# Will this change to a Trainium2 kernel pass its check?

The kernel runs 3 model parts in a row (electra, cnx2, lstm) on the 8 cores of one Trainium2 chip. It is written with Tile and Bass and kept as a source tree under src/, which a build step joins into one file. The check builds it, runs it in the instruction-level simulator with the race detector on, and compares the outputs with a reference. The source before the change passes.

## The change

~~~diff
--- a/src/cnx2/load.py
+++ b/src/cnx2/load.py
@@ -7,11 +7,10 @@
     return vectors.column(env, "c_chan", CHANNEL, f"cnx2_{name}", kind)
 def hid(env, name):
     return vectors.column(env, "c_hid", HID, f"cnx2_{name}")
-def loads(env):
-    out = vectors.loads(env, "c_chan", CHANNEL) + vectors.loads(env, "c_hid", HID)
-    for b in "01":
-        out.append((env.tile(f"c_up_{b}")[:], env.ins[f"cnx2_w_up{b}"][:, :].rearrange("(k p) c -> p k c", p=128)))
-        out.append((env.tile(f"c_down_{b}")[:], env.ins[f"cnx2_w_down{b}"][:, :].rearrange("(k p) c -> p k c", p=128)))
+def loads(env, b):
+    out = vectors.loads(env, "c_chan", CHANNEL) + vectors.loads(env, "c_hid", HID) if b == 0 else []
+    for name, weight in (("c_up", "w_up"), ("c_down", "w_down")):
+        out.append((env.tile(f"{name}_{b}")[:], env.ins[f"cnx2_{weight}{b}"][:, :].rearrange("(k p) c -> p k c", p=128)))
     return out
 def edges(env):
     nc, x, mask = env.nc, env.tile("c_x"), env.tile("c_mask")
@@ -19,26 +18,27 @@
         nc.gpsimd.memset(tile[..., :HALO], 0.0)
         nc.gpsimd.memset(tile[..., HALO + POS :], 0.0)
     nc.gpsimd.memset(mask[:, HALO : HALO + POS], 1.0)
-def prepare(env, b):
-    nc, bls = env.nc, env.tile("c_bls")
-    if b == 0:
-        vectors.turn(env, "c_chan", BANKS["prepare"])
-        vectors.turn(env, "c_hid", BANKS["prepare"])
+def prepare_vectors(env):
+    vectors.turn(env, "c_chan", BANKS["prepare"])
+    vectors.turn(env, "c_hid", BANKS["prepare"])
+    for b in range(2):
+        env.nc.vector.tensor_tensor(env.tile("c_bls")[:, :, b], chan(env, f"b_down{b}"), chan(env, f"ls{b}"), ALU.mult)
+def diagonals(env, b):
+    taps, diag = chan(env, f"taps{b}", "bf"), env.tile(f"c_diag_{b}")
+    ident = env.tile("ident")[:].unsqueeze(1).broadcast_to([128, TAPS, 128])
+    for c in range(CT):
+        env.nc.gpsimd.tensor_tensor(diag[:, c * TAPS : (c + 1) * TAPS, :], ident, spread(taps[:, c, :], 2, 128), ALU.mult)
         yield
-    nc.vector.tensor_tensor(bls[:, :, b], chan(env, f"b_down{b}"), chan(env, f"ls{b}"), ALU.mult)
-    taps, diag = chan(env, f"taps{b}", "bf"), env.tile(f"c_diag_{b}")
-    for c in range(CT):
-        ident = env.tile("ident")[:].unsqueeze(1).broadcast_to([128, TAPS, 128])
-        nc.vector.tensor_tensor(diag[:, c * TAPS : (c + 1) * TAPS, :], ident, spread(taps[:, c, :], 2, 128), ALU.mult)
-        yield
+def prepare_bias(env, b):
     vectors.add_through(env, hid(env, f"b_up{b}"), env.tile(f"c_up_{b}"), chan(env, f"b_a{b}", "bf"), BANKS["prepare"])
     yield
 def window(env):
-    nc, x, win, res = env.nc, env.tile("c_x"), env.tile("c_win_0"), env.tile("c_res_0")
+    nc, x, win = env.nc, env.tile("c_x"), env.tile("c_win_0")
     at = bass.ds(env.ranks["vector"] * OWN, WIN)
     nc.vector.tensor_copy(win[:, 0:4, :], x[:, :, at])
     nc.vector.tensor_copy(win[:, 4:6, :], win[:, 0:2, :])
-    yield
+def residual(env):
+    nc, win, res, at = env.nc, env.tile("c_win_0"), env.tile("c_res_0"), bass.ds(env.ranks["vector"] * OWN, WIN)
     nc.vector.tensor_tensor(res[:], win[:], spread(env.tile("c_bls")[:, :, 0], 2, WIN), ALU.add)
     nc.vector.tensor_tensor(res[:], res[:], env.tile("c_mask")[:, at].unsqueeze(1).broadcast_to([128, CT, WIN]), ALU.mult)
 
--- a/src/common/env.py
+++ b/src/common/env.py
@@ -18,6 +18,7 @@
     exchange: Any = None
     stream: Any = None
     ranks: dict = field(default_factory=dict)
+    later: dict = field(default_factory=dict)
     dram: dict = field(default_factory=dict)
     def tile(self, name):
         return self.arena.tile(name)
--- a/src/electra/load.py
+++ b/src/electra/load.py
@@ -16,22 +16,22 @@
     nc.sync.dma_start(out=t("e_bqk")[0:64, :], in_=i["b_q"][:].unsqueeze(1))
     nc.sync.dma_start(out=t("e_bqk")[64:128, :], in_=i["b_k"][:].unsqueeze(1))
     nc.sync.dma_start(out=t("e_bv")[:], in_=i["b_v"][:].unsqueeze(0))
+    for out, in_ in vectors.loads(env, "e_chan", CHANNEL):
+        nc.scalar.dma_start(out=out, in_=in_)
 def loads(env):
     i = {n.removeprefix("electra_"): v for n, v in env.ins.items() if n.startswith("electra_")}
     t = env.tile
     return [
-        *vectors.loads(env, "e_chan", CHANNEL),
+        (t("e_wo")[:], i["w_o"][:, :].rearrange("(k p) c -> p k c", p=128)),
         (t("e_bup_rows")[:], i["b_up"][:].rearrange("(k p) -> k p", p=128)),
-        (t("e_wo")[:], i["w_o"][:, :].rearrange("(k p) c -> p k c", p=128)),
         (t("e_up")[:], i["w_up"][:, :].rearrange("(k p) c -> p k c", p=128)),
         (t("e_down")[:], i["w_down"][:, :].rearrange("(k p) c -> p k c", p=128)),
     ]
-def prepare(env):
-    nc, b_up, up = env.nc, env.tile("e_bup"), env.tile("e_up")
+def prepare_vectors(env):
     vectors.turn(env, "e_chan", PROJECT["vectors"])
-    nc.vector.tensor_tensor(env.tile("e_bsum")[:], chan(env, "b_a"), chan(env, "b_down"), ALU.add)
-    flip(env, b_up[:].unsqueeze(1), [env.tile("e_bup_rows")[:]], PROJECT["vectors"], nc.vector.tensor_copy)
-    yield
-    vectors.add_through(env, b_up[:], up, chan(env, "b_a", "bf"), PROJECT["vectors"])
-    yield
+    env.nc.vector.tensor_tensor(env.tile("e_bsum")[:], chan(env, "b_a"), chan(env, "b_down"), ALU.add)
+def prepare_bias(env):
+    b_up = env.tile("e_bup")
+    flip(env, b_up[:].unsqueeze(1), [env.tile("e_bup_rows")[:]], PROJECT["vectors"], env.nc.vector.tensor_copy)
+    vectors.add_through(env, b_up[:], env.tile("e_up"), chan(env, "b_a", "bf"), PROJECT["vectors"])
 
--- a/src/lstm/load.py
+++ b/src/lstm/load.py
@@ -30,7 +30,7 @@
 def prepare(env):
     nc = env.nc
     vectors.turn(env, "l_hid", BANKS["prepare"])
-    nc.vector.tensor_copy(env.tile("l_c")[:], env.tile("l_c0")[:])
+    nc.vector.tensor_copy(env.tile("l_gc")[:, 1], env.tile("l_c0")[:])
     nc.gpsimd.memset(env.tile("l_h")[:, WIDE:], 0.0)
     yield
     for k in range(XK):
--- a/src/lstm/plan.py
+++ b/src/lstm/plan.py
@@ -17,12 +17,12 @@
     "l_g": ([128, OWN], BF16, "c_load", "l_tail"),
     "l_b": ([128, OWN], BF16, "c_load", "l_tail"),
     "l_c0": ([128, WIDE], BF16, "c_load", "c_fold_1"),
-    "l_c": ([128, WIDE], F32, "c_load", "l_recur"),
+    "l_gc": ([128, 2, WIDE], F32, "c_load", "l_recur"),
     "l_h": ([128, 64], BF16, "c_load", "l_recur"),
     "l_hT": ([128, 2, 64], BF16, "c_load", "l_recur"),
     "l_trail": ([128, STEPS + 1, 8, 2, SEQ], BF16, "c_fold_1", "l_tail"),
-    "l_act": ([128, GATES, WIDE], F32, "l_recur", "l_recur"),
-    "l_tmp": ([128, 2, WIDE], F32, "l_recur", "l_recur"),
+    "l_act": ([128, 3, WIDE], F32, "l_recur", "l_recur"),
+    "l_tmp": ([128, 3, WIDE], F32, "l_recur", "l_recur"),
 }
 for i, (_, steps) in enumerate(CHUNKS):
     n = steps * SEQ
--- a/src/lstm/recur.py
+++ b/src/lstm/recur.py
@@ -22,14 +22,13 @@
         q, b = slot(kt)
         for out, cols in spots(ps):
             nc.tensor.matmul(out, lhsT=trail[:, i, q, b, :], rhs=back[:, kt, :, cols], start=False, stop=kt == KT - 1)
-    act, tmp, c, h = env.tile("l_act"), env.tile("l_tmp"), env.tile("l_c"), env.tile("l_h")
+    act, gc, tmp, h = env.tile("l_act"), env.tile("l_gc"), env.tile("l_tmp"), env.tile("l_h")
     nc.scalar.activation(act[:, 0:2], ps[:, 0:2], ACT.Sigmoid)
-    nc.scalar.activation(act[:, 2], ps[:, 2], ACT.Tanh)
-    nc.scalar.activation(act[:, 3], ps[:, 3], ACT.Sigmoid)
-    nc.vector.tensor_tensor(c[:], act[:, 1], c[:], ALU.mult)
-    nc.vector.tensor_tensor(tmp[:, 0], act[:, 0], act[:, 2], ALU.mult)
-    nc.vector.tensor_tensor(c[:], c[:], tmp[:, 0], ALU.add)
-    nc.scalar.activation(tmp[:, 1], c[:], ACT.Tanh)
-    nc.vector.tensor_tensor(h[:, :WIDE], act[:, 3], tmp[:, 1], ALU.mult)
+    nc.scalar.activation(gc[:, 0], ps[:, 2], ACT.Tanh)
+    nc.scalar.activation(act[:, 2], ps[:, 3], ACT.Sigmoid)
+    nc.vector.tensor_tensor(tmp[:, 0:2], act[:, 0:2], gc[:], ALU.mult)
+    nc.vector.tensor_tensor(gc[:, 1], tmp[:, 0], tmp[:, 1], ALU.add)
+    nc.scalar.activation(tmp[:, 2], gc[:, 1], ACT.Tanh)
+    nc.vector.tensor_tensor(h[:, :WIDE], act[:, 2], tmp[:, 2], ALU.mult)
     share(env, i + 1)
 
--- a/src/schedule.py
+++ b/src/schedule.py
@@ -29,48 +29,65 @@
 PLAN = consts.PLAN | E_PLAN | C_PLAN | L_PLAN
 LATE = {"e_attend_b": "c_up_0", "e_rows_b": "c_fold_1", "e_emit_a": "c_fold_1", "e_emit_b": "c_fold_1", "c_emit": "l_recur"}
 def settle(plan):
-    early = {"e_attend_b": "e_rows_a", "e_rows_b": "c_conv_0", "e_emit_a": "c_conv_0", "e_emit_b": "c_conv_0", "c_emit": "c_fold_1"}
+    early = {"e_attend_b": "e_rows_a", "e_rows_b": "e_rows_a", "e_emit_a": "c_conv_0", "e_emit_b": "c_conv_0", "c_emit": "c_fold_1"}
     return {name: (shape, dtype, early.get(first, first), LATE.get(last, last)) for name, (shape, dtype, first, last) in plan.items()}
 def electra_b(env):
-    yield from e_attend.row_max(env, SECOND)
-    yield from e_attend.weights(env, SECOND)
-    yield from e_attend.mix(env, SECOND)
-    e_attend.send(env, SECOND)
-    e_project.residual(env, SECOND)
-    yield
-    yield
     yield from e_rows.project_out(env, SECOND)
     yield from e_rows.mlp(env, SECOND)
     yield from e_emit.emit(env, SECOND)
+def send_b(env):
+    yield from e_attend.mix(env, SECOND)
+    e_attend.send(env, SECOND)
+    yield
+def run_all(stage):
+    for _ in stage:
+        pass
 def electra_a(env, filler):
     e_project.project(env)
-    yield from e_attend.row_max(env, FIRST)
+    e_load.prepare_vectors(env)
+    run_all(e_attend.row_max(env, FIRST))
     e_project.project_v(env)
-    yield from e_attend.weights(env, FIRST)
-    yield from e_attend.mix(env, FIRST)
+    run_all(e_attend.weights(env, FIRST))
+    c_load.prepare_vectors(env)
+    filler.add("diagonals 0", c_load.diagonals(env, 0))
+    filler.run(4)
+    run_all(e_attend.mix(env, FIRST))
     e_attend.send(env, FIRST)
-    for _ in e_load.prepare(env):
-        pass
-    e_project.residual(env, FIRST)
-    warm(env, 4)
-    yield 2
-    yield from e_rows.project_out(env, FIRST)
-    yield from e_rows.mlp(env, FIRST)
+    load_behind(env, "e_got_a")
+    filler.run(2)
+    for part in PARTS:
+        e_project.residual(env, part)
+    e_load.prepare_bias(env)
+    run_all(e_attend.row_max(env, SECOND))
+    run_all(e_attend.weights(env, SECOND))
+    filler.add("send b", send_b(env))
+    filler.add("diagonals 1", c_load.diagonals(env, 1))
+    filler.add("bias 0", c_load.prepare_bias(env, 0))
+    yield 0
+    for _ in e_rows.project_out(env, FIRST):
+        yield 1
+    for _ in e_rows.mlp(env, FIRST):
+        yield 0
     e_emit.hand_over(env, FIRST)
-    yield 4
-    filler.finish("cnx2 prepare 0")
+    load_behind(env, "c_x")
+    warm(env, 8)
+    filler.finish("bias 0")
     filler.add("electra emit", e_emit.emit(env, FIRST))
+    filler.add("bias 1", c_load.prepare_bias(env, 1))
     filler.add("electra b", electra_b(env))
-    yield from c_load.window(env)
+    filler.add("lstm prepare", l_load.prepare(env))
+    c_load.window(env)
 def cnx2(env, filler):
     for b in range(2):
-        filler.finish(f"cnx2 prepare {b}")
         norm = c_conv.conv(env, b)
-        yield 1
+        if b == 0:
+            c_load.residual(env)
         c_conv.norm_and_share(env, b, norm)
-        yield 4
+        load_behind(env, f"c_hall_{b}")
+        warm(env, 6)
+        yield 2
         c_mlp.up(env, b)
-        yield 3
+        yield 2
         c_mlp.respond(env, b)
         c_mlp.down(env, b)
         if b == 1:
@@ -78,13 +95,15 @@
             env.exchange.close()
             open_second_round(env)
             l_recur.share(env, 0)
-        yield 4
+        load_behind(env, f"c_got_{b}")
+        warm(env, 8)
+        yield 3
         c_fold.fold(env, b)
-        yield 1
 def lstm(env, filler):
     c_emit.hand_over(env)
     filler.add("cnx2 emit", c_emit.emit(env))
-    yield 2
+    warm(env, 6)
+    yield 1
     projection = l_tail.Projection(env)
     ps = l_recur.drive(env, 0)
     for i in range(STEPS):
@@ -100,6 +119,18 @@
     projection.step(STEPS - 1)
     filler.add("last tail", l_tail.tail(env, len(CHUNKS) - 1, projection.ps))
     filler.drain()
+def load_behind(env, landing):
+    env.stream.load(env.later.pop(landing, []), after=env.tile(landing)[:])
+def plan_loads(env):
+    ll = l_load.loads(env)
+    env.stream.load(e_load.loads(env) + c_load.loads(env, 0))
+    half = len(ll["back"]) // 2
+    env.later = {
+        "e_got_a": c_load.loads(env, 1) + ll["small"] + ll["in"],
+        "c_x": ll["back"][:half],
+        "c_hall_0": ll["back"][half:],
+        "c_got_0": ll["out"] + ll["up"] + ll["down"],
+    }
 def open_first_round(env):
     y0 = env.dram["y0"] = env.nc.dram_tensor("y0_rows", [640, 512], BF16)
     names = ["e_got_a", "c_x", "e_got_b", "c_hall_0", "c_sizes_0", "c_got_0", "c_hall_1", "c_sizes_1", "c_got_1"]
@@ -114,21 +145,17 @@
     env.arena = Arena(tc, stack, settle(PLAN), ORDER)
     print("SBUF bytes per partition:", env.arena.used)
     env.exchange, env.stream = Exchange(env), Stream(env)
-    env.ranks = {"sync": nc.sync.partition_id(), "vector": nc.vector.partition_id()}
     filler = Filler()
     with tc.manual_schedule():
+        env.ranks = {"sync": nc.sync.partition_id(), "vector": nc.vector.partition_id()}
         e_load.first(env)
         consts.make(env)
         warm(env, 10)
         c_load.edges(env)
         c_mlp.clear_edges(env)
-        ll = l_load.loads(env)
-        env.stream.load(e_load.loads(env) + c_load.loads(env) + sum(ll.values(), []))
+        plan_loads(env)
         open_first_round(env)
-        filler.add("cnx2 prepare 0", c_load.prepare(env, 0))
         weave(electra_a(env, filler), filler)
-        filler.add("cnx2 prepare 1", c_load.prepare(env, 1), first=True)
-        filler.add("lstm prepare", l_load.prepare(env))
         weave(cnx2(env, filler), filler)
         weave(lstm(env, filler), filler)
         env.exchange.close()
~~~

## Review

The diff moves loads behind landing tiles through env.stream.load with an after argument, rewrites settle and reorders stages in src/schedule.py. This look reads the unchanged schedule around those hunks: what are ORDER, LATE, weave, Filler, warm and the setup order before the change?

~~~text
$ cat -n src/schedule.py | sed -n '1,80p'
1	from src.cnx2 import conv as c_conv
2	from src.cnx2 import emit as c_emit
3	from src.cnx2 import fold as c_fold
4	from src.cnx2 import load as c_load
5	from src.cnx2 import mlp as c_mlp
6	from src.cnx2.config import SHARDS as C_SHARDS
7	from src.cnx2.plan import PLAN as C_PLAN, STAGES as C_STAGES
8	from src.common import consts
9	from src.common.arena import Arena
10	from src.common.env import BF16
11	from src.common.exchange import Exchange
12	from src.common.stream import Stream
13	from src.common.warm import warm
14	from src.common.weave import Filler, weave
15	from src.electra import attend as e_attend
16	from src.electra import emit as e_emit
17	from src.electra import load as e_load
18	from src.electra import project as e_project
19	from src.electra import rows as e_rows
20	from src.electra.config import FIRST, PARTS, SECOND, SHARDS as E_SHARDS
21	from src.electra.plan import PLAN as E_PLAN
22	from src.lstm import load as l_load
23	from src.lstm import recur as l_recur
24	from src.lstm import tail as l_tail
25	from src.lstm.config import CHUNKS, SHARDS as L_SHARDS, STEPS
26	from src.lstm.plan import PLAN as L_PLAN, STAGES as L_STAGES
27	SHARDS = E_SHARDS | C_SHARDS | L_SHARDS
28	ORDER = ["start", "c_load", "e_project", "e_attend_a", "e_rows_a", *C_STAGES[:-1], *L_STAGES, "end"]
29	PLAN = consts.PLAN | E_PLAN | C_PLAN | L_PLAN
30	LATE = {"e_attend_b": "c_up_0", "e_rows_b": "c_fold_1", "e_emit_a": "c_fold_1", "e_emit_b": "c_fold_1", "c_emit": "l_recur"}
31	def settle(plan):
32	    early = {"e_attend_b": "e_rows_a", "e_rows_b": "c_conv_0", "e_emit_a": "c_conv_0", "e_emit_b": "c_conv_0", "c_emit": "c_fold_1"}
33	    return {name: (shape, dtype, early.get(first, first), LATE.get(last, last)) for name, (shape, dtype, first, last) in plan.items()}
34	def electra_b(env):
35	    yield from e_attend.row_max(env, SECOND)
36	    yield from e_attend.weights(env, SECOND)
37	    yield from e_attend.mix(env, SECOND)
38	    e_attend.send(env, SECOND)
39	    e_project.residual(env, SECOND)
40	    yield
41	    yield
42	    yield from e_rows.project_out(env, SECOND)
43	    yield from e_rows.mlp(env, SECOND)
44	    yield from e_emit.emit(env, SECOND)
45	def electra_a(env, filler):
46	    e_project.project(env)
47	    yield from e_attend.row_max(env, FIRST)
48	    e_project.project_v(env)
49	    yield from e_attend.weights(env, FIRST)
50	    yield from e_attend.mix(env, FIRST)
51	    e_attend.send(env, FIRST)
52	    for _ in e_load.prepare(env):
53	        pass
54	    e_project.residual(env, FIRST)
55	    warm(env, 4)
56	    yield 2
57	    yield from e_rows.project_out(env, FIRST)
58	    yield from e_rows.mlp(env, FIRST)
59	    e_emit.hand_over(env, FIRST)
60	    yield 4
61	    filler.finish("cnx2 prepare 0")
62	    filler.add("electra emit", e_emit.emit(env, FIRST))
63	    filler.add("electra b", electra_b(env))
64	    yield from c_load.window(env)
65	def cnx2(env, filler):
66	    for b in range(2):
67	        filler.finish(f"cnx2 prepare {b}")
68	        norm = c_conv.conv(env, b)
69	        yield 1
70	        c_conv.norm_and_share(env, b, norm)
71	        yield 4
72	        c_mlp.up(env, b)
73	        yield 3
74	        c_mlp.respond(env, b)
75	        c_mlp.down(env, b)
76	        if b == 1:
77	            filler.drain()
78	            env.exchange.close()
79	            open_second_round(env)
80	            l_recur.share(env, 0)
~~~

ORDER has one e_attend_a and one e_rows_a stage, and old electra_b ran its SECOND attention as filler inside cnx2; weave and Filler live in src/common/weave.py. The diff's load_behind calls env.stream.load with after, and settle feeds Arena. Which lines make up the stream, exchange, arena, weave and warm code in src/common?

~~~text
$ grep -rnE '^ *(def|class|if|for|while|self|return|yield|with|nc|[a-z_.]+ =|[a-z_.]+\()' src/common/stream.py
1:class Stream:
2:    def __init__(self, env):
3:        self.env = env
4:    def load(self, pairs, after=None):
5:        nc = self.env.nc
6:        if after is not None:
7:            nc.sync.keepalive_nop([nc.sync.lower_ap(after)])
8:        for out, in_ in pairs:
9:            nc.sync.dma_start(out=out, in_=in_)
~~~

The diff passes after=env.tile(landing) to env.stream.load, and schedule.py line 12 imports Stream from src/common/stream.py. The landing tiles belong to the exchange that line 11 imports. Which queue and which wait does exchange.py use for a landing tile, and who increments?

~~~text
$ cat -n src/common/exchange.py | sed -n '1,70p'
1	from contextlib import ExitStack
2	from src.common.env import GROUPS
3	class Exchange:
4	    def __init__(self, env):
5	        self.env, self.stack, self.round, self.taken = env, None, None, 0
6	    def open(self, sems, landings):
7	        self.stack, self.taken = ExitStack(), 0
8	        self.round = self.stack.enter_context(self.env.tc.collective(replica_groups=GROUPS, shared_outs=landings, sems=sems))
9	    def close(self):
10	        assert self.taken == len(self.round.sems), (self.taken, len(self.round.sems))
11	        self.stack.close()
12	        self.round = None
13	    def send(self, pairs, landing, **pattern):
14	        sem, total = self.round.sems[self.taken], 0
15	        self.taken += 1
16	        for out, in_ in pairs:
17	            total += self.round.remote_dma_broadcast_einops(out, in_, remote_sem=sem, **pattern)
18	        self.round.wait_inc(sem, total, acquire=[landing])
19	    def gather(self, out, in_, pattern, landing=None, **how):
20	        self.send([(out, in_)], out if landing is None else landing, repeat=pattern, **how)
21	    def scatter(self, out, in_, pattern, landing=None, **how):
22	        self.send([(out, in_)], out if landing is None else landing, rearrange=pattern, **how)
~~~

Lines 4-9 of stream.py put a keepalive nop on the landing and then every DMA on nc.sync; lines 13-18 of exchange.py take semaphores in send order and end in wait_inc with acquire on the landing. The lifetimes in settle and l_gc feed Arena from schedule.py line 9. How does arena.py place tiles by stage, and what guards shared bytes?

~~~text
$ cat -n src/common/arena.py | sed -n '1,60p'
1	import concourse.bass as bass
2	from src.common.env import BF16, F32
3	SBUF_BYTES = 207 * 1024
4	BANK_BYTES = 2048
5	BANKS = 8
6	SIZE = {BF16: 2, F32: 4}
7	def width(shape, dtype):
8	    n = SIZE[dtype]
9	    for d in shape[1:]:
10	        n *= d
11	    return -(-n // 32) * 32
12	def lay_out(plan, order):
13	    at = {stage: i for i, stage in enumerate(order)}
14	    placed, offsets = [], {}
15	    for name, (shape, dtype, first, last) in sorted(plan.items(), key=lambda kv: (-width(*kv[1][:2]), kv[0])):
16	        a, b, w = at[first], at[last], width(shape, dtype)
17	        assert a <= b, name
18	        busy = sorted((lo, hi) for lo, hi, c, d in placed if not (d < a or b < c))
19	        spot = 0
20	        for lo, hi in busy:
21	            if spot + w <= lo:
22	                break
23	            spot = max(spot, hi)
24	        offsets[name] = spot
25	        placed.append((spot, spot + w, a, b))
26	        assert spot + w <= SBUF_BYTES, f"{name}: SBUF is full at {spot + w}"
27	    return offsets, max(hi for _, hi, _, _ in placed)
28	class Arena:
29	    def __init__(self, tc, stack, plan, order):
30	        self.plan, self.tiles, self.lasting = plan, {}, {}
31	        self.offsets, self.used = lay_out(plan, order)
32	        self.sbuf = stack.enter_context(tc.tile_pool(name="arena", bufs=1))
33	        self.psum = stack.enter_context(tc.tile_pool(name="banks", bufs=1, space=bass.MemoryType.PSUM))
34	        self.turns = {}
35	    def tile(self, name):
36	        if name not in self.tiles:
37	            shape, dtype, _, _ = self.plan[name]
38	            self.tiles[name] = self.sbuf.tile(list(shape), dtype, name=name, tag=name, offset=self.offsets[name])
39	        return self.tiles[name]
40	    def bank(self, at, shape, dtype=F32, name="bank"):
41	        assert at * BANK_BYTES + width(shape, dtype) <= BANKS * BANK_BYTES
42	        return self.psum.tile(list(shape), dtype, name=f"{name}_{at}", tag=f"{name}_{at}_{self.count()}", offset=at * BANK_BYTES)
43	    def fixed(self, key, at, shape, dtype=F32):
44	        if key not in self.lasting:
45	            self.lasting[key] = self.bank(at, shape, dtype, name=key)
46	        return self.lasting[key]
47	    def count(self):
48	        self.turns["n"] = self.turns.get("n", 0) + 1
49	        return self.turns["n"]
50	    def turn(self, banks, shape, dtype=F32, name="turn"):
51	        k = self.turns[banks] = self.turns.get(banks, -1) + 1
52	        return self.bank(banks[k % len(banks)], shape, dtype, name)
~~~

The settle hunk moves the e_rows_b start from c_conv_0 to e_rows_a, and schedule.py line 21 imports the electra PLAN. The read of stream.py and exchange.py does not give tile lifetimes. Which first and last stage does each electra tile carry, and which ones do moved SECOND stages, e_chan, e_bup and e_bup_rows use?

~~~text
$ cat -n src/electra/plan.py | sed -n '1,60p'
1	from src.common.env import BF16, F32
2	from src.common.norms import norm_plan
3	from src.common.vectors import rows_plan
4	from src.electra.config import CHANNEL, D, HEADS, HIDDEN, K, KEYS, KH, PARTS, ROWS
5	PLAN = rows_plan("e_chan", CHANNEL, D, "start", "e_rows_b") | {
6	    "e_x": ([128, KEYS, D], BF16, "start", "e_project"),
7	    "e_xT": ([128, K, ROWS], BF16, "start", "e_attend_b"),
8	    "e_wqk": ([128, K, 128], BF16, "start", "e_project"),
9	    "e_wv": ([128, K, 64], BF16, "start", "e_project"),
10	    "e_bqk": ([128, 1], BF16, "start", "e_project"),
11	    "e_bqk32": ([128, 1], F32, "start", "e_project"),
12	    "e_bv": ([1, 64], BF16, "start", "e_project"),
13	    "e_q": ([65, ROWS], BF16, "start", "e_attend_b"),
14	    "e_k": ([65, ROWS], BF16, "start", "e_attend_b"),
15	    "e_v": ([128, KEYS, 65], BF16, "start", "e_attend_b"),
16	    "e_wo": ([128, K, D], BF16, "start", "e_rows_b"),
17	    "e_up": ([128, K, HIDDEN], BF16, "start", "e_rows_b"),
18	    "e_down": ([128, KH, D], BF16, "start", "e_rows_b"),
19	    "e_bup_rows": ([KH, 128], BF16, "start", "e_rows_a"),
20	    "e_bup": ([128, KH], F32, "start", "e_rows_b"),
21	    "e_bsum": ([128, K], F32, "start", "e_rows_b"),
22	}
23	for p in PARTS:
24	    attend, rows = f"e_attend_{p.name}", f"e_rows_{p.name}"
25	    PLAN |= {
26	        f"e_max_{p.name}": ([128, 3], F32, attend, attend),
27	        f"e_p_{p.name}": ([128, KEYS, p.cols], BF16, attend, attend),
28	        f"e_rec_{p.name}": ([p.each, 2, 4], F32, attend, attend),
29	        f"e_mix_{p.name}": ([p.each, HEADS, 64], BF16, attend, rows),
30	        f"e_got_{p.name}": ([p.each, HEADS, 64], BF16, "start", rows),
31	        f"e_mixT_{p.name}": ([128, K, p.each], BF16, rows, rows),
32	        f"e_res_{p.name}": ([128, K, p.each], F32, attend, rows),
33	        f"e_h_{p.name}": ([128, K, p.each], BF16, rows, rows),
34	        f"e_hid_{p.name}": ([128, KH, p.each], BF16, rows, rows),
35	        f"e_yT_{p.name}": ([128, K, p.each], BF16, rows, f"e_emit_{p.name}"),
36	        f"e_y_{p.name}": ([p.each, D], BF16, rows, f"e_emit_{p.name}"),
37	    }
38	    PLAN |= norm_plan(f"e_n1_{p.name}", K, p.each, rows, rows) | norm_plan(f"e_n2_{p.name}", K, p.each, rows, rows)
~~~

arena.py places SBUF tiles by width and stage span, so bytes can be shared between spans that do not meet; plan.py gives e_attend_b tiles spans that settle starts at e_rows_a. Open hazards: tile or PSUM bank reuse under moved stages, semaphore order of e_got_b against c_x, sync-queue blocking. How do the tail of the schedule and open_first_round bind semaphores?

~~~text
$ cat -n src/schedule.py | sed -n '80,145p'
80	            l_recur.share(env, 0)
81	        yield 4
82	        c_fold.fold(env, b)
83	        yield 1
84	def lstm(env, filler):
85	    c_emit.hand_over(env)
86	    filler.add("cnx2 emit", c_emit.emit(env))
87	    yield 2
88	    projection = l_tail.Projection(env)
89	    ps = l_recur.drive(env, 0)
90	    for i in range(STEPS):
91	        l_recur.step(env, i, ps)
92	        if i + 1 < STEPS:
93	            ps = l_recur.drive(env, i + 1)
94	        if i > 0:
95	            projection.step(i - 1)
96	            for c, (first, steps) in enumerate(CHUNKS):
97	                if first + steps == i:
98	                    filler.add(f"tail {c}", l_tail.tail(env, c, projection.ps))
99	        yield 2
100	    projection.step(STEPS - 1)
101	    filler.add("last tail", l_tail.tail(env, len(CHUNKS) - 1, projection.ps))
102	    filler.drain()
103	def open_first_round(env):
104	    y0 = env.dram["y0"] = env.nc.dram_tensor("y0_rows", [640, 512], BF16)
105	    names = ["e_got_a", "c_x", "e_got_b", "c_hall_0", "c_sizes_0", "c_got_0", "c_hall_1", "c_sizes_1", "c_got_1"]
106	    env.exchange.open(len(names) + 2, [env.tile(n)[:] for n in names] + [y0[:, :]])
107	def open_second_round(env):
108	    y1 = env.dram["y1"] = env.nc.dram_tensor("y1_rows", [384, 768], BF16)
109	    y2 = env.dram["y2"] = env.nc.dram_tensor("y2_rows", [384, 1536], BF16)
110	    names = ["l_x", "l_trail", "l_rows", *(f"l_{t}_{i}" for i in range(len(CHUNKS)) for t in ("all_stats", "hin", "hall"))]
111	    env.exchange.open(2 + STEPS + 1 + 4 * len(CHUNKS), [env.tile(n)[:] for n in names] + [y1[:, :], y2[:, :]])
112	def run(env, stack):
113	    nc, tc = env.nc, env.tc
114	    env.arena = Arena(tc, stack, settle(PLAN), ORDER)
115	    print("SBUF bytes per partition:", env.arena.used)
116	    env.exchange, env.stream = Exchange(env), Stream(env)
117	    env.ranks = {"sync": nc.sync.partition_id(), "vector": nc.vector.partition_id()}
118	    filler = Filler()
119	    with tc.manual_schedule():
120	        e_load.first(env)
121	        consts.make(env)
122	        warm(env, 10)
123	        c_load.edges(env)
124	        c_mlp.clear_edges(env)
125	        ll = l_load.loads(env)
126	        env.stream.load(e_load.loads(env) + c_load.loads(env) + sum(ll.values(), []))
127	        open_first_round(env)
128	        filler.add("cnx2 prepare 0", c_load.prepare(env, 0))
129	        weave(electra_a(env, filler), filler)
130	        filler.add("cnx2 prepare 1", c_load.prepare(env, 1), first=True)
131	        filler.add("lstm prepare", l_load.prepare(env))
132	        weave(cnx2(env, filler), filler)
133	        weave(lstm(env, filler), filler)
134	        env.exchange.close()
~~~

The electra plan lines show spans but not PSUM: arena.bank places every bank by number with no span. The moved calls use BANKS and PROJECT, so the bank numbers decide whether interleaved filler can share one. Which bank numbers, fixed keys and turns does each stage over src take, and where?

~~~text
$ grep -rnE 'BANKS\b.*=|PROJECT\b.*=|ATTEND\b.*=|^ +"[a-z_0-9]+": (\(|\[)?[0-9]|\.(bank|fixed|turn)\(|(BANKS|PROJECT|ATTEND|ROWS_BANKS)\[' src
src/electra/config.py:27:PROJECT = {"flip": (0, 1, 2), "qk": (3, 4), "v": 5, "vectors": (5, 6)}
src/electra/project.py:11:        flip(env, xT[:, :, t * 128 : (t + 1) * 128], [x[:, t, k * 128 : (k + 1) * 128] for k in range(K)], PROJECT["flip"], copy)
src/electra/project.py:15:    ps = env.arena.turn(PROJECT["qk"], [128, part.cols], name="qk")
src/electra/project.py:22:    ps = env.arena.bank(PROJECT["v"], [128, KEYS, 64], name="v")
src/electra/rows.py:14:    ps = env.arena.bank(part.banks["out"], [128, K, n], name="out")
src/electra/rows.py:29:        ps = env.arena.turn(part.banks["up"], [128, GROUP, n], name="up")
src/electra/rows.py:36:    ps, last = env.arena.bank(part.banks["down"], [128, K, n], name="down"), (KH - 1, K - 1)
src/electra/attend.py:6:        ps = env.arena.turn(part.banks["scores"], [128, 2, 512], name="scores")
src/electra/attend.py:12:    row = env.arena.bank(part.banks["row"], [1, part.tiles, 128], name="maxrow")
src/electra/attend.py:20:        ps = env.arena.turn(part.banks["keys"], [128, part.cols], name="keys")
src/electra/attend.py:28:    ps = env.arena.bank(part.banks["mix"], [n, 2, 512], name="mix")
src/electra/load.py:31:    vectors.turn(env, "e_chan", PROJECT["vectors"])
src/electra/load.py:33:    flip(env, b_up[:].unsqueeze(1), [env.tile("e_bup_rows")[:]], PROJECT["vectors"], nc.vector.tensor_copy)
src/electra/load.py:35:    vectors.add_through(env, b_up[:], up, chan(env, "b_a", "bf"), PROJECT["vectors"])
src/cnx2/config.py:15:BANKS = {"prepare": (5, 6), "conv": 0, "sums": (1, 2), "up": (0, 1, 2), "total": 3, "down": (0, 1, 2, 3, 4), "fold": 0}
src/cnx2/mlp.py:14:        ps = env.arena.turn(BANKS["up"], [128, 8, OWN], name="up")
src/cnx2/mlp.py:26:    ps = env.arena.bank(BANKS["total"], [128, 8 * HT], name="total")
src/cnx2/mlp.py:40:        ps = env.arena.turn(BANKS["down"], [128, n], name="down")
src/cnx2/conv.py:6:    norm = ColumnNorm(env, f"c_n_{b}", BANKS["sums"], chan(env, f"g_a{b}"), EPS)
src/cnx2/conv.py:7:    u = env.arena.bank(BANKS["conv"], [128, CT, OWN], name="conv")
src/cnx2/fold.py:8:    ps = env.arena.bank(BANKS["fold"], [128, CT, got.shape[3]], name="fold")
src/cnx2/load.py:25:        vectors.turn(env, "c_chan", BANKS["prepare"])
src/cnx2/load.py:26:        vectors.turn(env, "c_hid", BANKS["prepare"])
src/cnx2/load.py:34:    vectors.add_through(env, hid(env, f"b_up{b}"), env.tile(f"c_up_{b}"), chan(env, f"b_a{b}", "bf"), BANKS["prepare"])
src/common/warm.py:6:    ps = env.arena.fixed("junk", JUNK_BANK, [128, 512], F32)
src/common/arena.py:5:BANKS = 8
src/common/arena.py:45:            self.lasting[key] = self.bank(at, shape, dtype, name=key)
src/common/arena.py:52:        return self.bank(banks[k % len(banks)], shape, dtype, name)
src/common/transposes.py:5:    ps = env.arena.turn(banks, [width, len(blocks), n + n % 2], BF16, name="flip")
src/common/vectors.py:32:    ps = env.arena.turn(banks, [128, tiles], name="bias")
src/common/norms.py:35:        s = env.arena.turn(self.banks, [128, n], name="mean")
src/common/norms.py:40:        v = env.arena.turn(self.banks, [n, 1], name="var")
src/common/norms.py:46:        self.rstd = env.arena.turn(self.banks, [128, n], name="rstd")
src/lstm/recur.py:12:    ps = env.arena.turn(BANKS["gates"], [128, GATES, WIDE], name="gates")
src/lstm/config.py:21:BANKS = {"prepare": (5, 6), "gates": (0, 1), "proj": (2, 3), "flip": (4,), "up": (5,), "down": (6,)}
src/lstm/tail.py:18:            self.ps = env.arena.turn(BANKS["proj"], [steps * SEQ, OWN], name="proj")
src/lstm/tail.py:37:    flip(env, znT[:, 0:1, :], [t("znb")[:, 0:128]], BANKS["flip"], nc.vector.tensor_copy)
src/lstm/tail.py:38:    flip(env, znT[0:64, 1:2, :], [t("znb")[:, 128:192]], BANKS["flip"], nc.vector.tensor_copy)
src/lstm/tail.py:42:    ups = env.arena.turn(BANKS["up"], [128, HT, n], name="lup")
src/lstm/tail.py:52:    ys = env.arena.turn(BANKS["down"], [n, OWN], name="ldown")
(41 lines in all)
~~~

Semaphores go by send order, eleven in the first round, and cnx2 BANKS has prepare at 5 and 6, out of reach of conv, sums, up, total and down. The SECOND mix and bias 0 are now queued as filler ahead of FIRST rows, and no finish call is printed for bias 1. Which banks do the electra parts take, and where do their stages yield?

~~~text
$ grep -rnE 'yield|^def |banks|Part\(|BANK|FIRST|SECOND|dma_start|exchange\.' src/electra
src/electra/config.py:15:    banks: dict
src/electra/config.py:22:FIRST = Part("a", 256, 48, 0, dict(scores=(0, 2), keys=(4, 5, 6), mix=0, row=4, flip=(2, 3), out=4, sums=(2, 3), up=(0, 1, 2, 3), down=5))
src/electra/config.py:23:SECOND = Part("b", 0, 32, 384, dict(scores=(5,), keys=(5, 6), mix=5, row=5, flip=(5, 6), out=5, sums=(6, 6), up=(5, 6), down=5))
src/electra/config.py:24:PARTS = (FIRST, SECOND)
src/electra/project.py:7:def transpose_x(env):
src/electra/project.py:12:def project_qk(env, part):
src/electra/project.py:20:def project_v(env):
src/electra/project.py:28:def project(env):
src/electra/project.py:36:def residual(env, part):
src/electra/rows.py:8:def tiles(env, part):
src/electra/rows.py:10:def project_out(env, part):
src/electra/rows.py:12:    got, norm = t("got")[:].rearrange("p h e -> p (h e)"), ColumnNorm(env, f"e_n1_{part.name}", part.banks["sums"], chan(env, "g_a"), EPS)
src/electra/rows.py:13:    flip(env, t("mixT")[:], [got[:, k * 128 : (k + 1) * 128] for k in range(K)], part.banks["flip"], nc.vector.tensor_copy)
src/electra/rows.py:14:    ps = env.arena.bank(part.banks["out"], [128, K, n], name="out")
src/electra/rows.py:20:    yield
src/electra/rows.py:22:    yield
src/electra/rows.py:25:def mlp(env, part):
src/electra/rows.py:29:        ps = env.arena.turn(part.banks["up"], [128, GROUP, n], name="up")
src/electra/rows.py:35:        yield
src/electra/rows.py:36:    ps, last = env.arena.bank(part.banks["down"], [128, K, n], name="down"), (KH - 1, K - 1)
src/electra/rows.py:41:            yield
src/electra/rows.py:42:    norm = ColumnNorm(env, f"e_n2_{part.name}", part.banks["sums"], chan(env, "g_m"), EPS)
src/electra/rows.py:47:    yield
src/electra/attend.py:3:def row_max(env, part):
src/electra/attend.py:6:        ps = env.arena.turn(part.banks["scores"], [128, 2, 512], name="scores")
src/electra/attend.py:11:        yield
src/electra/attend.py:12:    row = env.arena.bank(part.banks["row"], [1, part.tiles, 128], name="maxrow")
src/electra/attend.py:16:    yield
src/electra/attend.py:17:def weights(env, part):
src/electra/attend.py:20:        ps = env.arena.turn(part.banks["keys"], [128, part.cols], name="keys")
src/electra/attend.py:24:            yield
src/electra/attend.py:25:def mix(env, part):
src/electra/attend.py:28:    ps = env.arena.bank(part.banks["mix"], [n, 2, 512], name="mix")
src/electra/attend.py:38:            yield
src/electra/attend.py:39:def send(env, part):
src/electra/attend.py:40:    env.exchange.scatter(env.tile(f"e_got_{part.name}")[:], env.tile(f"e_mix_{part.name}")[:], "R p S e -> S p R e")
src/electra/load.py:5:def chan(env, name, kind="cols"):
src/electra/load.py:7:def first(env):
src/electra/load.py:11:    nc.sync.dma_start(out=t("e_x")[:, 0:3, :], in_=rows[0])
src/electra/load.py:12:    nc.sync.dma_start(out=t("e_x")[:, 3:5, :], in_=rows[1])
(57 lines in all)
~~~

Config lines 22-23 give FIRST down bank 5 and SECOND mix bank 5, and mix yields at attend.py line 38 with its PSUM tile live. The diff runs send_b as filler around FIRST project_out, then mlp FIRST with yield 0. After how many steps does mix SECOND last touch banks 5 and 6?

~~~text
$ cat -n src/electra/attend.py | sed -n '1,42p'
1	from src.common.env import ACT, ALU, AXIS
2	from src.electra.config import KEYS, SCALE
3	def row_max(env, part):
4	    nc, q, k, m = env.nc, env.tile("e_q"), env.tile("e_k"), env.tile(f"e_max_{part.name}")
5	    for t in range(part.tiles):
6	        ps = env.arena.turn(part.banks["scores"], [128, 2, 512], name="scores")
7	        lo = part.col + t * 128
8	        for h in range(2):
9	            nc.tensor.matmul(ps[:, h, :320], lhsT=q[0:64, lo : lo + 128], rhs=k[0:64, h * 320 : (h + 1) * 320], start=True, stop=True)
10	        nc.vector.tensor_reduce(out=m[:, t : t + 1], in_=ps[:, :, :320], axis=AXIS.XY, op=ALU.max)
11	        yield
12	    row = env.arena.bank(part.banks["row"], [1, part.tiles, 128], name="maxrow")
13	    for t in range(part.tiles):
14	        nc.tensor.transpose(row[:, t, :], m[:, t : t + 1], env.tile("ident32")[:])
15	    nc.vector.tensor_scalar(q[64:65, part.col : part.col + part.cols], row[:], -1.0, None, op0=ALU.mult)
16	    yield
17	def weights(env, part):
18	    nc, q, k, p = env.nc, env.tile("e_q"), env.tile("e_k"), env.tile(f"e_p_{part.name}")
19	    for t in range(KEYS):
20	        ps = env.arena.turn(part.banks["keys"], [128, part.cols], name="keys")
21	        nc.tensor.matmul(ps[:], lhsT=k[:, t * 128 : (t + 1) * 128], rhs=q[:, part.col : part.col + part.cols], start=True, stop=True)
22	        nc.scalar.activation(p[:, t, :], ps[:], ACT.Exp, scale=SCALE)
23	        if t % 2:
24	            yield
25	def mix(env, part):
26	    nc, p, v, n = env.nc, env.tile(f"e_p_{part.name}"), env.tile("e_v"), part.each
27	    out, rec = env.tile(f"e_mix_{part.name}"), env.tile(f"e_rec_{part.name}")
28	    ps = env.arena.bank(part.banks["mix"], [n, 2, 512], name="mix")
29	    for s in range(8):
30	        lo = (s % 4) * 65
31	        for t in range(KEYS):
32	            nc.tensor.matmul(ps[:, s // 4, lo : lo + 65], lhsT=p[:, t, s * n : (s + 1) * n], rhs=v[:, t, :], start=t == 0, stop=t == KEYS - 1)
33	        if s % 4 == 3:
34	            h = s // 4
35	            got = ps[:, h, : 4 * 65].rearrange("p (s e) -> p s e", e=65)
36	            nc.vector.reciprocal(rec[:, h, :], got[:, :, 64])
37	            nc.vector.tensor_tensor(out[:, 4 * h : 4 * h + 4, :], got[:, :, 0:64], rec[:, h, :].unsqueeze(2).broadcast_to([n, 4, 64]), ALU.mult)
38	            yield
39	def send(env, part):
40	    env.exchange.scatter(env.tile(f"e_got_{part.name}")[:], env.tile(f"e_mix_{part.name}")[:], "R p S e -> S p R e")
~~~

Attend lines 28-38: mix is one tile of two banks, 5 and 6, finished only on its second step, and the send takes a third. diagonals 0 yields CT times, against the steps of run(4) and run(2), so a stage paused at its last yield could eat a step. How do Filler.run, finish, drain and weave count steps?

~~~text
$ cat -n src/common/weave.py | sed -n '1,60p'
1	DONE = object()
2	class Filler:
3	    def __init__(self):
4	        self.queue = []
5	    def add(self, name, stage, first=False):
6	        self.queue.insert(0 if first else len(self.queue), (name, stage))
7	    def run(self, quanta):
8	        while quanta > 0 and self.queue:
9	            if next(self.queue[0][1], DONE) is DONE:
10	                self.queue.pop(0)
11	            else:
12	                quanta -= 1
13	    def finish(self, name):
14	        while any(n == name for n, _ in self.queue):
15	            self.run(1)
16	    def drain(self):
17	        self.run(1 << 30)
18	def weave(chain, filler):
19	    for quanta in chain:
20	        filler.run(quanta or 0)
~~~

weave.py lines 7-16: a finished stage costs no step, so two project_out yields run both halves of mix before FIRST down takes bank 5. Still open: stage spans of the cnx2 tiles moved by the diff. In which stages do c_diag_1, c_bls, c_mask, c_win_0, c_res_0 and the weights live?

~~~text
$ cat -n src/cnx2/plan.py | sed -n '1,60p'
1	from src.cnx2.config import CHANNEL, CT, HID, HT, MINE, OWN, PADDED, TAPS, C, WIN
2	from src.common.env import BF16, F32
3	from src.common.norms import norm_plan
4	from src.common.vectors import rows_plan
5	PLAN = rows_plan("c_chan", CHANNEL, C, "c_load", "c_fold_1") | rows_plan("c_hid", HID, MINE, "c_load", "c_fold_1")
6	PLAN |= {
7	    "c_x": ([128, 4, PADDED], BF16, "start", "c_window"),
8	    "c_mask": ([128, PADDED], BF16, "c_load", "c_window"),
9	    "c_bls": ([128, CT, 2], F32, "c_load", "c_fold_1"),
10	}
11	for b in "01":
12	    win = WIN if b == "0" else OWN
13	    first = "c_window" if b == "0" else "c_down_0"
14	    conv, up, down, fold = (f"c_{stage}_{b}" for stage in ("conv", "up", "down", "fold"))
15	    PLAN |= {
16	        f"c_diag_{b}": ([128, CT * TAPS, 128], BF16, "c_load", conv),
17	        f"c_up_{b}": ([128, CT, MINE], BF16, "c_load", up),
18	        f"c_down_{b}": ([128, HT, C], BF16, "c_load", down),
19	        f"c_win_{b}": ([128, CT, WIN], BF16, first, conv),
20	        f"c_res_{b}": ([128, CT, win], F32, first, fold),
21	        f"c_h_{b}": ([128, CT, OWN], BF16, conv, up),
22	        f"c_hall_{b}": ([128, 8, CT, OWN], BF16, "start", up),
23	        f"c_mlp_{b}": ([128, HT, PADDED], BF16, "c_load" if b == "0" else up, down),
24	        f"c_junk_{b}": ([128, 384], BF16, up, up),
25	        f"c_size_{b}": ([128, HT], F32, up, down),
26	        f"c_sizes_{b}": ([128, 8, HT], F32, "start", down),
27	        f"c_scale_{b}": ([128, HT], F32, up, down),
28	        f"c_mean_{b}": ([128, 1], F32, up, down),
29	        f"c_send_{b}": ([128, 8, CT, win], BF16, down, fold),
30	        f"c_got_{b}": ([128, 8, CT, win], BF16, "start", fold),
31	        f"c_new_{b}": ([128, CT, win], F32, fold, "c_emit"),
32	    }
33	    PLAN |= norm_plan(f"c_n_{b}", CT, OWN, conv, conv)
34	PLAN |= {
35	    "c_y": ([128, CT, OWN], BF16, "c_fold_1", "l_recur"),
36	    "c_rows": ([OWN, C], BF16, "c_emit", "l_recur"),
37	}
38	STAGES = ["c_window", *(f"c_{s}_{b}" for b in "01" for s in ("conv", "up", "down", "fold")), "c_emit"]
~~~

cnx2 plan line 8 ends c_mask at c_window, yet the diff's residual reads c_mask after conv(0), in c_conv_0, where c_h_0 and c_n_0 begin (lines 21, 33). c_diag, c_up, c_down start at c_load. Which sizes and remaining spans decide whether c_n_0 tiles can be placed on c_mask's bytes?

~~~text
$ grep -rnE '^[A-Z][A-Z0-9_]*(, [A-Z0-9_]+)* = ([0-9(]|[A-Z]+ *(//|\*|\+|-))|f?"[^ec"][^"]*": \(\[|^(CHANNEL|HID) = |def conv|norm\.[a-z]+\(' src
src/electra/config.py:2:D, HEADS, DIM, HIDDEN, ROWS = 512, 8, 64, 2048, 640
src/electra/config.py:3:K = D // 128
src/electra/config.py:4:KH = HIDDEN // 128
src/electra/config.py:5:KEYS = ROWS // 128
src/electra/config.py:6:EPS = 1e-5
src/electra/config.py:7:SCALE = 0.125
src/electra/config.py:8:SPLIT = ("core_a", "core_b", "hbm")
src/electra/config.py:24:PARTS = (FIRST, SECOND)
src/electra/config.py:26:CHANNEL = [(f"electra_{n}", 1) for n in ("b_o", "g_a", "b_a", "b_down", "g_m", "b_m")]
src/electra/rows.py:7:GROUP = 4
src/electra/rows.py:19:        nc.vector.tensor_tensor(norm.tile(what)[:], ps[:], t("res")[:], ALU.add)
src/electra/rows.py:21:    norm.run(t("h")[:])
src/electra/rows.py:23:    norm.scaled(t("res")[:])
src/electra/rows.py:44:        nc.vector.tensor_tensor(norm.tile(what)[:], ps[:], t("res")[:], ALU.add)
src/electra/rows.py:45:    norm.run(norm.tile("c")[:])
src/electra/rows.py:46:    nc.vector.tensor_tensor(t("yT")[:], norm.tile("c")[:], spread(chan(env, "b_m"), 2, n), ALU.add)
src/cnx2/config.py:1:C, HIDDEN, POS, TAPS = 768, 3072, 384, 7
src/cnx2/config.py:2:CT = C // 128
src/cnx2/config.py:3:OWN, HALO = 48, 3
src/cnx2/config.py:4:WIN = OWN + 2 * HALO
src/cnx2/config.py:5:PADDED = POS + 2 * HALO
src/cnx2/config.py:6:HT = 3
src/cnx2/config.py:7:MINE = HT * 128
src/cnx2/config.py:8:EPS = 1e-6
src/cnx2/config.py:9:SPLIT = ("core_a", "core_b", "hbm")
src/cnx2/config.py:13:CHANNEL = [(f"cnx2_{n}{b}", 7 if n == "taps" else 1) for b in "01" for n in ("taps", "g_a", "b_a", "b_down", "ls")]
src/cnx2/config.py:14:HID = [(f"cnx2_{n}{b}", 1) for b in "01" for n in ("b_up", "grn")]
src/cnx2/conv.py:4:def conv(env, b):
src/cnx2/conv.py:11:    nc.vector.tensor_copy(norm.tile("ub")[:], u[:])
src/cnx2/conv.py:12:    nc.scalar.copy(norm.tile("u")[:], u[:])
src/cnx2/conv.py:15:    norm.run(env.tile(f"c_h_{b}")[:])
src/common/warm.py:2:JUNK_BANK = 7
src/common/warm.py:3:PLAN = {"junk": ([128, 512], BF16, "start", "end")}
src/common/arena.py:3:SBUF_BYTES = 207 * 1024
src/common/arena.py:4:BANK_BYTES = 2048
src/common/arena.py:5:BANKS = 8
src/common/consts.py:5:    "ident": ([128, 128], BF16, "start", "end"),
src/common/consts.py:6:    "ident32": ([128, 128], F32, "start", "end"),
src/common/consts.py:7:    "ones32": ([128, 128], F32, "start", "end"),
src/common/consts.py:8:    "half": ([128, 1], F32, "start", "end"),
(92 lines in all)
~~~

The sizes show c_mask at 780 bytes, rounded to 800, and c_x at 3120, rounded to 3136; conv.py lines 11-12 copy u into c_n_0 tiles ub and u. Those lines do not show where c_mask lies, since the norm plans and parts of the lstm plan stayed unprinted. Open: c_mask read one stage late. Does the changed kernel pass the check?

## Verdict

1. The diff puts later weight loads behind landings, moves SECOND row_max and weights ahead of FIRST rows, moves diagonals to gpsimd and delays residual past conv(0).
2. Sync queue: stream.py 4-9 holds nc.sync at a nop on the landing. Each load_behind is placed after the send or stage expected to fill it, so a cycle is unlikely; the engine of wait_inc was not read.
3. Semaphores: exchange.py 13-18 takes one per send. The order moves for sends on each core alike, each with its own semaphore.
4. PSUM: SECOND mix spans banks 5 and 6, FIRST down uses 5. The six diagonal steps are spent by run(4) and run(2), CT being 6. weave.py 7-12 charges nothing for a finished stage, so the two project_out yields finish both mix halves (attend.py 28-38) before down.
5. finish("bias 0") runs send b, diagonals 1 and bias 0 before cnx2. Bias 1 has no finish; it likely runs within the nine steps before up(1), but emit.py's yields were not read.
6. Spans: c_diag, c_up, c_down begin at c_load; starting e_rows_b earlier lengthens the spans of its tiles, the total bytes then in use were not worked out.
7. Weightiest, still open: cnx2/plan.py 8 ends c_mask at c_window, while residual reads it after conv.py 11-12 write c_n_0 tiles. arena.py 15-25 takes the lowest fit; larger dead holes such as c_x likely lie lower, so overlap is unlikely.
8. Other users of l_c were not searched. Likely passes.

Forecast: passes.

## The check

~~~text
tile_stack_electra_cnx2_lstm.py: 32 modules, 1099 lines
Relative error of output 0 in the simulator: 2.750e-03
Relative error of output 1 in the simulator: 4.249e-03
Relative error of output 2 in the simulator: 5.154e-03
1 passed
~~~

## What the pass rests on

The changed kernel passed, errors at most 5.154e-03. The count filler.run(2) leaves both project_out steps to mix SECOND before FIRST down takes bank 5. Were mix half done then, its tile would be used after bank 5 went on. How does the library release a tile with an explicit offset, and which messages name tile slots?

~~~text
$ grep -rnE 'tile slot|def release|_release\(|overlap|offset=|uninitialized|potentially conflicting' lib/concourse/tile.py
(library or docs, not printed)
~~~

The search gave lines 78, 596 and 2147-2149 of lib/concourse/tile.py, which speak of overlap between views and waits but not of slot release, so the question of release stays open. Which library file places a tile at an explicit offset and decides when an older tile over those bytes is released?

~~~text
$ grep -rnE 'offset: *(int|Optional)|tile slot|manual_schedule|release_tile|releases? (of|the|a|an) .*(tile|slot)|older tile|implicit.*release' lib/concourse
(library or docs, not printed)
~~~

The listing pointed to lib/concourse/tile_rust.pyi line 128 for a tile's explicit offset and line 667 for manual_schedule; what becomes of an older tile under an explicit offset is not shown yet. What does the stub around line 128 say of placement and of the wait on an earlier tile over the same bytes?

~~~text
$ cat -n lib/concourse/tile_rust.pyi | sed -n '95,172p'
(library or docs, not printed)
~~~

The stub at tile_rust.pyi lines 111-129 gives tile an offset argument and says nothing of release, so the question is still open. Do the pages in docs say what happens when a tile at a fixed offset lies over an older one that is used again later?

~~~text
$ grep -rnE 'offset=|overlapp|tile slot|last use|releas(e|ed|es) (the|a|of|when|its|on|after)|another tensor' docs
(library or docs, not printed)
~~~

The search pointed to docs/trainium-docs/programming-models/02-tile.md, lines 48-65: SBUF or PSUM tiles placed with offset= can lie over each other, and the first write of such a tile waits for the last use of tiles written earlier on its bytes. What does that passage say of an old tile that is used again after a newer tile took its bytes?

~~~text
$ cat -n docs/trainium-docs/programming-models/02-tile.md | sed -n '46,66p'
(library or docs, not printed)
~~~

The passage answers in part: a tile placed with offset= holds back its first write until tiles written before it on those bytes have been used for the last time; a deadlock at the compile is named there for particular cases. The count in filler.run(2) keeps mix SECOND clear of FIRST down in bank 5. Does one step fewer produce such a cycle?

The six steps of diagonals 0 are taken by filler.run(4) and filler.run(2), so the two steps that project_out FIRST grants finish both halves of mix SECOND before mlp FIRST writes its down tile in bank 5. With run(1), the first granted step goes to the sixth diagonal, and mix stays half done with its tile over banks 5 and 6. The down matmuls must then wait for the last use of the mix tile, whose matmuls stand behind them on the tensor engine, so Tile's scheduler should find a deadlock at the build.

~~~diff
--- a/src/schedule.py
+++ b/src/schedule.py
@@ -54,7 +54,7 @@
     run_all(e_attend.mix(env, FIRST))
     e_attend.send(env, FIRST)
     load_behind(env, "e_got_a")
-    filler.run(2)
+    filler.run(1)
     for part in PARTS:
         e_project.residual(env, part)
     e_load.prepare_bias(env)
~~~

Deadlock at the build: Tile's scheduler refuses the kernel because the FIRST down tile in bank 5 waits for the release of the SECOND mix tile, whose remaining matmuls come later on the tensor engine.

~~~text
tile_stack_electra_cnx2_lstm.py: 32 modules, 1099 lines
E   concourse.bass_interp.DeadlockException: Deadlock detected!
E   Tile down_5_717 (needed by I-718, InstMatmult from src/electra/rows.py:39) is waiting for a slot of tag 'down_5_43' of pool 'banks' (bufs=1); live tiles on the bytes of that tag's free slots: mix_5_607.
E   If tiles on the same bytes must be live at the same time, give one of them other bytes, for example with offset= or a larger ring window.
Core 0 deadlocked waiting for tile slot down_5_717 (space=PSUM, bytes=262144, tag=Some("down_5_43_banks_98")) in I-718
(cores stuck: [0]; every core's waits and its program are in check.log)
1 failed
~~~

## Why

In src/schedule.py, filler.run(4) and filler.run(2) take the six steps of diagonals 0, so the two steps granted during project_out FIRST issue both halves of mix SECOND, whose PSUM tile covers banks 5 and 6, before mlp FIRST writes its down tile in bank 5. With run(1), only the first half came before, and Tile's scheduler refused the build: down_5_717, needed by the matmul at src/electra/rows.py:39, waited for a slot while mix_5_607 was live on its bytes. The runs isolate this count alone, not residual's late read of c_mask or the loads behind landings. In these runs the build held where both halves of mix SECOND were issued on one side of FIRST's down matmuls, and failed where those matmuls came between the halves.

Read before the verdict: src/schedule.py:1-80, src/common/exchange.py:1-70, src/common/arena.py:1-60, src/electra/plan.py:1-60, src/schedule.py:80-145, src/electra/attend.py:1-42, src/common/weave.py:1-60, src/cnx2/plan.py:1-60.
